# Will this change to a Trainium2 kernel pass its check?

The kernel runs 3 model parts in a row (fnetb, mingru, cerebras) on the 8 cores of one Trainium2 chip. It is written with Tile and Bass and kept as a source tree under src/, which a build step joins into one file. The check builds it, runs it in the instruction-level simulator with the race detector on, and compares the outputs with a reference. The source before the change passes.

## The change

~~~diff
--- a/src/cerebras/dense.py
+++ b/src/cerebras/dense.py
@@ -16,12 +16,13 @@
     c.act.by(c.ACT.activation(mem["hidden3"][:, f, :], bank[:, 0:128], GELU, bias=c.columns.col(UP_BIAS, f), scale=1.0))
     ring.done(c, 4 + f % 4, c.act)
     return c.act.n
-def down(core, f, ready):
-    c, counts = core, []
-    w = c.stream.use(f"cd{f}")
-    wait(c.PE, c.act, ready)
+def down(core, chunks, ready):
+    c, counts, w = core, [], [core.stream.by_name[f"cd{f}"].tensor for f in range(6)]
+    c.stream.use(*(f"cd{f}" for f in chunks))
     for b in range(4):
-        ins = c.PE.matmul(c.bank[b][:, 0:384], lhsT=c.mem["hidden3"][:, f, :], rhs=w[:, 384 * b : 384 * b + 384], start=f == 0, stop=f == 5, skip_group_check=True)
+        for f in chunks:
+            wait(c.PE, c.act, ready[f])
+            ins = c.PE.matmul(c.bank[b][:, 0:384], lhsT=c.mem["hidden3"][:, f, :], rhs=w[f][:, 384 * b : 384 * b + 384], start=f == 0, stop=f == 5, skip_group_check=True)
         counts.append(c.pe.by(ins))
     return counts
 def shares(core, ready):
@@ -30,9 +31,8 @@
     for f in range(6):
         hidden.append(up(c, f, ready))
         if f >= 2:
-            down(c, f - 2, hidden[f - 2])
-    down(c, 4, hidden[4])
-    counts = down(c, 5, hidden[5])
+            down(c, (f - 2,), hidden)
+    counts = down(c, (4, 5), hidden)
     c.stream.free(*(f"{n}{k}" for n in ("cu", "cd") for k in range(6)))
     c.holds(c.pe, *c.names("h2_t", "hidden3"), *c.bank)
     c.holds(c.act, *c.names("hidden3", "cols"))
--- a/src/cerebras/finish.py
+++ b/src/cerebras/finish.py
@@ -6,7 +6,7 @@
     wait(c.DVE, c.pe, summed)
     v = c.dve.by(c.DVE.tensor_tensor(mem["y_own"][:], c.bank[4][:, 0:192], mem["x_own"][:], op=A.add))
     wait(c.POOL, c.dve, v)
-    c.links.to_root(2, lambda r: gather[:, 192 * r : 192 * r + 192], lambda r: mem["y_own"][:])
+    c.links.to_root(c.links.root[2][0], lambda r: gather[:, 192 * r : 192 * r + 192], mem["y_own"][:])
     c.holds(c.dve, *c.names("x_own", "y_own"), c.bank[4])
     c.holds(c.pool, mem["y_own"], gather)
 
--- a/src/cerebras/heads.py
+++ b/src/cerebras/heads.py
@@ -2,42 +2,44 @@
 from src.common import ring
 from src.common.ready import nudge
 from src.common.tick import wait
-from src.cerebras.config import Q_BIAS
+from src.cerebras.config import K_BIAS, Q_BIAS
+A = mybir.AluOpType
 IDENTITY = mybir.ActivationFunctionType.Identity
 def of_head(ap, i):
     return ap.rearrange("p (b h) -> p h b", h=3)[:, i]
 def query(core, ready):
+    c, mem = core, core.mem
+    wait(c.ACT, c.pe, product(c, "q", 2, ready))
+    for i in range(3):
+        ins = c.ACT.activation(of_head(mem["q_t"][:], i), c.bank[2][:, 64 * i : 64 * i + 64], IDENTITY, bias=c.columns.col(Q_BIAS, i), scale=1.0)
+    c.act.by(ins)
+    c.holds(c.act, mem["q_t"], mem["cols"], c.bank[2])
+    return c.act.n
+def key(core, ready):
+    c, mem = core, core.mem
+    wait(c.DVE, c.pe, product(c, "k", 3, ready))
+    for i in range(3):
+        ins = c.DVE.tensor_scalar(of_head(mem["k_t"][:], i), c.bank[3][:, 64 * i : 64 * i + 64], c.columns.col(K_BIAS, i), None, op0=A.add)
+    c.dve.by(ins)
+    c.holds(c.dve, mem["k_t"], mem["cols"], c.bank[3])
+    return c.dve.n
+def product(core, n, bank, ready):
     c, mem, order = core, core.mem, list(ready)
-    w = c.stream.use(*(f"cq{k}" for k in range(3)))
+    w = c.stream.use(*(f"c{n}{k}" for k in range(3)))
     for i in range(3):
         for k in order:
             wait(c.PE, *ready[k])
             lhsT, first, last = w[k // 4][:, k % 4, 128 * i : 128 * i + 128], k == order[0], k == order[-1]
-            ins = c.PE.matmul(c.bank[2][:, 64 * i : 64 * i + 64], lhsT=lhsT, rhs=mem["h_t"][:, k, :], start=first, stop=last)
-            if i == 0 and not last:
+            ins = c.PE.matmul(c.bank[bank][:, 64 * i : 64 * i + 64], lhsT=lhsT, rhs=mem["h_t"][:, k, :], start=first, stop=last)
+            if n == "q" and i == 0 and not last:
                 nudge(c)
-    wait(c.ACT, c.pe, c.pe.by(ins))
-    c.stream.free(*(f"cq{k}" for k in range(3)))
-    for i in range(3):
-        ins = c.ACT.activation(of_head(mem["q_t"][:], i), c.bank[2][:, 64 * i : 64 * i + 64], IDENTITY, bias=c.columns.col(Q_BIAS, i), scale=1.0)
-    c.act.by(ins)
-    c.holds(c.pe, mem["h_t"], c.bank[2])
-    c.holds(c.act, mem["q_t"], mem["cols"], c.bank[2])
-    return c.act.n
-def key(core, half):
-    c, mem = core, core.mem
-    w = c.stream.use(*(f"ck{k}" for k in range(3)))
+    v = c.pe.by(ins)
+    c.stream.free(*(f"c{n}{k}" for k in range(3)))
+    c.holds(c.pe, mem["h_t"], c.bank[bank])
+    return v
+def value(core, half):
+    c, mem, out = core, core.mem, ring.take(core, 4)[:, 0:384]
     wait(c.PE, c.dve, half)
-    for i in range(3):
-        for k in range(6):
-            lhsT = w[k // 2][:, k % 2, 128 * i : 128 * i + 128]
-            ins = c.PE.matmul(c.bank[3][:, 128 * i : 128 * i + 128], lhsT=lhsT, rhs=mem["h_half"][:, k, :], start=i == k == 0, stop=i == 2 and k == 5, skip_group_check=True)
-    v = c.pe.by(ins)
-    c.stream.free(*(f"ck{k}" for k in range(3)))
-    c.holds(c.pe, mem["h_half"], c.bank[3])
-    return v
-def value(core):
-    c, mem, out = core, core.mem, ring.take(core, 4)[:, 0:384]
     w = c.stream.use(*(f"cv{k}" for k in range(3)))
     wait(c.PE, *c.last.now)
     for k in range(6):
--- a/src/cerebras/intake.py
+++ b/src/cerebras/intake.py
@@ -31,13 +31,18 @@
         c.holds(tick, mem["h_t"], c.bank[h], mem["cols"])
     c.holds(c.pe, *c.names("rows_in", "ident"), c.bank[0], c.bank[1])
     return {j: ready[j] for i in range(3) for j in (i, 6 + i, 3 + i, 9 + i)}
-def flip_others(core, counts, ready):
-    c, mem, out, bank = core, core.mem, core.mem["h_half"], core.bank[0][:, 0:384].rearrange("p (i t) -> p i t", i=6)
+def others(core):
+    return core.bank[0][:, 0:384].rearrange("p (i t) -> p i t", i=6)
+def flip_others(core, counts):
+    c, mem, bank = core, core.mem, others(core)
     wait(c.PE, c.dve, counts[0])
     wait(c.PE, c.act, counts[1])
     for i in range(6):
         ins = c.PE.matmul(bank[:, i, :], lhsT=mem["rows_in"][64:128, 128 * i : 128 * i + 128], rhs=mem["ident"][64:128, 64:128], start=True, stop=True)
-    v = c.pe.by(ins)
+    c.holds(c.pe, *c.names("rows_in", "ident"), c.bank[0])
+    return c.pe.by(ins)
+def join_others(core, v, ready):
+    c, mem, out, bank = core, core.mem, core.mem["h_half"], others(core)
     waits(c.DVE, ready.values())
     c.DVE.tensor_copy(out[:, :, 0:64], mem["h_t"][:, bass.ds(c.places.first[6], 6), :])
     wait(c.DVE, c.pe, v)
@@ -46,7 +51,6 @@
     w = c.dve.by(c.DVE.tensor_tensor(scaled, bank, columns(GAIN), op=A.mult))
     wait(c.DVE, c.dve, w)
     w = c.dve.by(c.DVE.tensor_tensor(out[:, :, 64:128], scaled, columns(BIAS), op=A.add))
-    c.holds(c.pe, *c.names("rows_in", "ident"), c.bank[0])
     c.holds(c.dve, *c.names("h_t", "h_half", "gained", "cols"), c.bank[0])
     return w
 
--- a/src/cerebras/mix.py
+++ b/src/cerebras/mix.py
@@ -20,8 +20,7 @@
                 lhsT, rhs = mem["values"][:, q, 128 * s : 128 * s + 128], mem["weights_t"][:, s, 4 * q : 4 * q + 4]
                 c.PE.matmul(out[:, 4 * q : 4 * q + 4], lhsT=lhsT, rhs=rhs, start=q == s == 0, stop=False, skip_group_check=True)
     ins = new(c, spread)
-    c.marks["mixed"] = c.pe, c.pe.by(ins)
-    wait(c.DVE, *c.pe.now)
+    wait(c.DVE, c.pe, c.pe.by(ins))
     v = c.dve.by(c.DVE.tensor_copy(mem["mix_t"][:], out[:, 0:192]))
     c.holds(c.pe, *c.names("new_v", "spread", "values", "weights_t"), out)
     c.holds(c.dve, mem["mix_t"], out)
@@ -31,6 +30,7 @@
     waits(c.POOL, [c.links.sent.now, c.links.lent.now])
     wait(c.POOL, *c.links.ends.now)
     wait(c.POOL, c.dve, mixed)
-    c.links.gather(c.links.mix, mem["all_mix"][:], mem["mix_t"][:], settle=False)
+    c.links.gather(c.links.mix, mem["all_mix"][:], mem["mix_t"][:], settle=False, read=c.links.mix_sent)
+    c.marks["mix sent"] = c.links.mix_sent.now
     c.holds(c.pool, mem["mix_t"], mem["all_mix"])
 
--- a/src/cerebras/out.py
+++ b/src/cerebras/out.py
@@ -23,10 +23,10 @@
     wait(c.DVE, c.pe, summed)
     c.DVE.tensor_copy(x[:, 0:96].bitcast(BF), out)
     v = c.dve.by(c.DVE.bn_stats(x[:, 96:102], out))
-    c.marks["summed"] = c.dve, v
     c.dve.by(c.DVE.tensor_copy(mem["x_own"][:], out))
     wait(c.POOL, c.dve, v)
-    c.links.gather(c.links.x, mem["all_x"][:], x[:])
+    c.links.gather(c.links.x, mem["all_x"][:], x[:], read=c.links.x_sent)
+    c.marks["x sent"] = c.links.x_sent.now
     c.holds(c.dve, x, mem["x_own"], c.bank[0])
     c.holds(c.pool, x, mem["all_x"])
 
--- a/src/cerebras/pair.py
+++ b/src/cerebras/pair.py
@@ -1,32 +1,5 @@
 from src.common import ring
 from src.common.tick import wait
-from src.cerebras.config import K_BIAS
-from src.cerebras.heads import of_head
-from concourse import mybir
-A = mybir.AluOpType
-def own(bank):
-    return bank[:, 0:384].rearrange("p (i t) -> p i t", i=3)[:, :, 0:64]
-def send_key(core, k):
-    c, mem = core, core.mem
-    wait(c.DVE, c.pe, k)
-    piece = c.bank[3][:, 0:384].rearrange("p (i t) -> p i t", i=3)[:, :, 64:128]
-    v = c.dve.by(c.DVE.tensor_copy(mem["k_out"][:].rearrange("p (i t) -> p i t", i=3), piece))
-    wait(c.POOL, c.dve, v)
-    c.links.to_pair(c.links.keys, c.links.sent, mem["k_in"][:], mem["k_out"][:])
-    c.holds(c.dve, mem["k_out"], c.bank[3])
-    c.holds(c.pool, *c.names("k_in", "k_out"))
-def receive_key(core):
-    c, mem = core, core.mem
-    wait(c.PE, *c.links.keys.now)
-    wait(c.PE, *c.dve.now)
-    v = c.pe.by(c.PE.matmul(own(c.bank[3]), lhsT=mem["ident"][:], rhs=mem["k_in"][:].rearrange("p (i t) -> p i t", i=3), start=False, stop=True, skip_group_check=True))
-    wait(c.DVE, c.pe, v)
-    for i in range(3):
-        ins = c.DVE.tensor_scalar(of_head(mem["k_t"][:], i), own(c.bank[3])[:, i, :], c.columns.col(K_BIAS, i), None, op0=A.add)
-    c.holds(c.pe, *c.names("ident", "k_in"), c.bank[3])
-    c.dve.by(ins)
-    c.holds(c.dve, mem["k_t"], mem["cols"], c.bank[3])
-    return c.dve.n
 def send_value(core, v):
     c, mem = core, core.mem
     wait(c.ACT, c.pe, v)
--- a/src/cerebras/plan.py
+++ b/src/cerebras/plan.py
@@ -4,8 +4,8 @@
     "quarter": ("const", 6624, (128, 192), BF),
     "flipped_keys": ("keys", 0, (128, 192, 128), BF), "values": ("values", 0, (128, 48, 512), BF),
     "row_in": ("act", 16896, (128, 768), BF), "rows_in": ("act", 23040, (128, 768), BF), "stat_in": ("act", 39584, (128, 8), F32),
-    "h_half": ("act", 10240, (128, 6, 128), BF), "gained": ("act", 1536, (128, 384), F32), "k_out": ("act", 11776, (128, 192), BF),
-    "k_in": ("act", 18432, (128, 192), BF), "v_out": ("act", 23040, (128, 384), BF), "v_in": ("act", 21696, (64, 384), BF),
+    "h_half": ("act", 10240, (128, 6, 128), BF), "gained": ("act", 1536, (128, 384), F32),
+    "v_out": ("act", 23040, (128, 384), BF), "v_in": ("act", 18432, (64, 384), BF),
     "all_mix": ("act", 26112, (128, 8, 192), BF),
     "all_x": ("act", 18432, (128, 8, 102), F32), "x_sent": ("act", 29600, (128, 102), F32), "h_t": ("act", 3072, (128, 12, 64), BF), "q_t": ("act", 4608, (128, 192), BF),
     "k_t": ("act", 4992, (128, 192), BF), "qk": ("act", 5376, (128, 192), F32), "new_v": ("act", 36608, (64, 384), BF),
@@ -26,7 +26,7 @@
     return [(f"value{i}", source[:, 3 * i : 3 * i + 3, :], tensor, tensor[:, 3 * i : 3 * i + 3, :], key) for i in range(first, last)]
 def heads(ins):
     chunks = lambda name, c: ins[f"cerebras_w_{name}"].rearrange("(k c p) d -> k p c d", p=128, c=c)
-    return [(f"c{n}{k}", chunks(n, 2 * u)[k], (128, 2 * u, 384), u) for n, u in (("q", 2), ("k", 1), ("v", 1)) for k in range(3)]
+    return [(f"c{n}{k}", chunks(n, 2 * u)[k], (128, 2 * u, 384), u) for n, u in (("q", 2), ("k", 2), ("v", 1)) for k in range(3)]
 def dense(ins):
     up = ins["cerebras_w_up"].rearrange("(k c p) d -> k p c d", p=128, c=2)
     down = ins["cerebras_w_down"]
--- a/src/cerebras/scores.py
+++ b/src/cerebras/scores.py
@@ -2,19 +2,16 @@
 from src.common.tick import wait, waits
 from src.cerebras.keys import BANKS
 A = mybir.AluOpType
-def cached(core, keys, q, first, last):
+def cached(core, keys, q):
     c, mem = core, core.mem
     assert keys.n == BANKS
     wait(c.PE, c.act, q)
     for i in range(4, 8):
         waits(c.PE, c.evacuated[i])
-    for f in range(first, last):
+    for f in range(192):
         ins = c.PE.matmul(c.bank[1][:, f : f + 1], lhsT=mem["flipped_keys"][:, f, :], rhs=mem["q_t"][:, f : f + 1], start=True, stop=True)
+    wait(c.DVE, c.pe, c.pe.by(ins))
     c.holds(c.pe, *c.names("flipped_keys", "q_t"), c.bank[1])
-    return c.pe.by(ins)
-def copy(core, scored):
-    c, mem = core, core.mem
-    wait(c.DVE, c.pe, scored)
     v = c.dve.by(c.DVE.tensor_copy(mem["scores"][:], c.bank[1][:, 0:192]))
     c.holds(c.dve, mem["scores"], c.bank[1])
     return v
--- a/src/common/exchange.py
+++ b/src/common/exchange.py
@@ -20,11 +20,12 @@
         self.sent, self.lent, self.cast, self.read = (tick(n) for n in ("sent", "lent", "cast", "read"))
         self.pair, self.shared = ([tick(f"{n}{e}") for e in range(k)] for n, k in (("pair", 5), ("shared", 3)))
         self.ends, self.mix, self.x = (tick(n) for n in ("ends_in", "mix_in", "x_in"))
+        self.mix_sent, self.x_sent = tick("mix_sent"), tick("x_sent")
         self.shares = tick("shares_in")
         self.rows, self.stats, self.slices = (tick(n) for n in ("rows_in", "stats_in", "slices_in"))
-        self.others, self.keys, self.news = (tick(n) for n in ("others_in", "keys_in", "news_in"))
+        self.others, self.news = (tick(n) for n in ("others_in", "news_in"))
         self.hello = tick("hello")
-        self.root = [tick(f"root{i}") for i in range(3)]
+        self.root = [[tick(f"root{i}{h}") for h in range(2 if i == 1 else 1)] for i in range(3)]
         self.reads = dict.fromkeys(range(8), 0)
         self.waited = dict.fromkeys(range(8), 0)
     def to_pair(self, arrived, read, theirs, mine):
@@ -34,13 +35,13 @@
         arrived.arrives(16)
         read.arrives(16)
         return c.pool.by(c.POOL.nop())
-    def gather(self, arrived, theirs, mine, settle=True, pattern="R p f -> S p R f"):
-        c, G = self.core, self.core.POOL
-        G.remote_dma_broadcast_einops(theirs, mine, arrived.sem, self.cast.sem, repeat=pattern)
-        self.cast.arrives(G.remote_dma_broadcast_local_sem_inc)
+    def gather(self, arrived, theirs, mine, settle=True, pattern="R p f -> S p R f", read=None):
+        c, G, read = self.core, self.core.POOL, read or self.cast
+        G.remote_dma_broadcast_einops(theirs, mine, arrived.sem, read.sem, repeat=pattern)
+        read.arrives(G.remote_dma_broadcast_local_sem_inc)
         arrived.arrives(16)
         if settle:
-            wait(G, *self.cast.now)
+            wait(G, *read.now)
         c.pool.by(G.nop())
     def deal(self, arrived, theirs, mine):
         c, G = self.core, self.core.POOL
@@ -79,10 +80,10 @@
     def put_in_order(self, arrived, theirs, mine):
         send = lambda arm, rank: sum(self.transfer(arm, rank, arrived, theirs(rank % 2 ^ i), mine(rank, i)) for i in (0, 1))
         return self.arms(send, lambda rank: self.core.POOL.wait_ge(arrived.sem, 32))
-    def to_root(self, i, theirs, mine):
-        G, arrived = self.core.POOL, self.root[i]
-        send = lambda arm, rank: self.transfer(arm, 0, arrived, theirs(rank), mine(rank))
-        return self.arms(send, lambda rank: G.wait_ge(arrived.sem, 96) if rank == 0 else None)
+    def to_root(self, arrived, theirs, mine, ranks=range(8)):
+        G, count = self.core.POOL, 12 * len(ranks)
+        send = lambda arm, rank: self.transfer(arm, 0, arrived, theirs(rank), mine) if rank in ranks else 0
+        return self.arms(send, lambda rank: G.wait_ge(arrived.sem, count) if rank == 0 else None)
     def greet(self, after):
         c, t = self.core, self.core.mem["hello"]
         v = c.dve.by(c.DVE.memset(t[:, 0:8], 0.0))
--- a/src/common/stream.py
+++ b/src/common/stream.py
@@ -1,12 +1,12 @@
 from src.common.arena import REGION
 from src.common.tick import Tick, wait, waits
 UNIT, UNITS, DEPTH, DEEP = 1536, REGION["ring"][1] // 1536, 6, 9
-RUN, SHORT = 1536, 512
+RUN = 1536
 PART = 2048
-def cut(out, source, most):
+def cut(out, source):
     shape = out.shape
     n, d = (1, shape[1]) if len(shape) == 2 else shape[1:]
-    run = most if 2 * d > most else None
+    run = RUN if 2 * d > RUN else None
     if len(shape) == 2:
         k = -(-2 * d // PART)
         return [(out[:, i * d // k : (i + 1) * d // k], source[:, i * d // k : (i + 1) * d // k], run) for i in range(k)]
@@ -22,7 +22,7 @@
     def __init__(self, core):
         self.core, self.ticks = core, [Tick(core.tc, f"load{i}") for i in range(DEEP)]
         self.rows, self.loads, self.by_name, self.next, self.head, self.issued = [], [], {}, 0, 0, 0
-        self.flown, self.run, self.depth = [], RUN, DEPTH
+        self.flown, self.depth = [], DEPTH
         self.placed = {}
     def list(self, rows):
         for row in rows:
@@ -37,8 +37,6 @@
             self.rows.append(load)
             self.loads.append(load)
             self.by_name[name] = load
-    def cut_at(self, run):
-        self.run = run
     def keep(self, depth):
         self.depth = depth
     def pump(self):
@@ -61,7 +59,7 @@
         return True
     def fly(self, out, source, tensor, free):
         c, raised = self.core, []
-        for to, piece, run in cut(out, source, self.run):
+        for to, piece, run in cut(out, source):
             tick = self.ticks[len(self.flown) % DEEP]
             if len(self.flown) >= self.depth:
                 wait(c.SP, *self.flown[-self.depth])
--- a/src/main.py
+++ b/src/main.py
@@ -8,7 +8,7 @@
         "mingru_w_y": (None, PAIR), "mingru_w_u": (None, PAIR), "mingru_w_f": (None, PAIR), "mingru_b_u": (PAIR,),
         "mingru_b_f": (PAIR,), "mingru_w_o": (PAIR, None), "mingru_w_mgate": (None, PAIR), "mingru_w_mup": (None, PAIR),
         "mingru_w_mdown": (PAIR, None),
-        "cerebras_w_q": (None, GROUP), "cerebras_w_k": (PAIR, GROUP), "cerebras_w_v": (PAIR, GROUP), "cerebras_b_q": (GROUP,),
+        "cerebras_w_q": (None, GROUP), "cerebras_w_k": (None, GROUP), "cerebras_w_v": (PAIR, GROUP), "cerebras_b_q": (GROUP,),
         "cerebras_b_k": (GROUP,), "cerebras_b_v": (GROUP,), "cerebras_k_past": (PAIR, GROUP, None, None),
         "cerebras_v_past": (PAIR, GROUP, None, None), "cerebras_w_o": (None, ALL), "cerebras_b_o": (ALL,),
         "cerebras_w_up": (None, ALL), "cerebras_b_up": (ALL,), "cerebras_w_down": (ALL, None), "cerebras_b_down": (ALL,),
--- a/src/plan.py
+++ b/src/plan.py
@@ -1,7 +1,7 @@
 from src.cerebras import config as cerebras_config
 from src.cerebras import plan as cerebras
 from src.common import columns, consts, shared
-from src.common.stream import DEEP, DEPTH, RUN, SHORT
+from src.common.stream import DEEP, DEPTH
 from src.common.tick import wait
 from src.fnetb import config as fnetb_config
 from src.fnetb import plan as fnetb
@@ -29,7 +29,6 @@
     deep, shallow = (lambda: core.stream.keep(DEEP)), (lambda: core.stream.keep(DEPTH))
     rows += [*gates[1:3], shallow, *gates[3:], *keys(2, 4), *y, *o, *keys(4, 7), deep, *gated[:2], *early(0, 2), *keys(7, 10), *gated[2:], shallow]
     rows += [*keys(10, 14), *gated_down, deep, *early(2, 8), shallow, *keys(14, 16), *later(8, 12), ("block sent",), *heads[:2], ("rows sent",)]
-    rows += [*heads[2:], *later(12, 16), *dense[:6]]
-    rows += [("mixed",), lambda: core.stream.cut_at(SHORT), *dense[6:8], ("summed",), lambda: core.stream.cut_at(RUN), *dense[8:]]
+    rows += [*heads[2:], *later(12, 16), *dense[:7], ("mix sent",), *dense[7:8], ("x sent",), *dense[8:]]
     core.stream.list(rows)
 
--- a/src/schedule.py
+++ b/src/schedule.py
@@ -17,15 +17,16 @@
     plan.place(c)
     plan.stream(c)
     c.turned, c.keys, c.pairs, c.scanned = [], Keys(c), 0, [0, 0]
-    c.parts = [[c.nc.dram_tensor(f"gather{i}{n}", [256, 768], BF) for n in range(4)] for i in (0, 1)]
+    c.parts = [[c.nc.dram_tensor(f"gather{i}{h}", [4, 128, 768], BF) for h in (0, 1)] for i in (0, 1)]
     c.third = c.nc.dram_tensor("gather2", [128, 1536], BF)
     with c.section("all layers"):
         fnet_layer(c)
         gates_part(c)
         attention(c, hand_over(c, gated_part(c)))
         dense_part(c)
-    wide = lambda ap: ap.rearrange("(a b) d -> a (b d)", b=4)
-    stores = [(wide(outs[i][256 * n : 256 * n + 256, :]), wide(part[:, :])) for i, parts in enumerate(c.parts) for n, part in enumerate(parts)]
+    rows = lambda ap, h: ap.rearrange("(g h a b) d -> h g a (b d)", g=4, h=2, b=4)[h]
+    wide = lambda ap: ap.rearrange("g (a b) d -> g a (b d)", b=4)
+    stores = [(rows(outs[i][:, :], h)[g : g + 2], wide(part[g : g + 2])) for i, parts in enumerate(c.parts) for h, part in enumerate(parts) for g in (0, 2)]
     for some in (stores, [(outs[2][:, :], c.third[:, :])]):
         store(c, some)
 def store(c, pairs):
@@ -33,10 +34,10 @@
         if arm.logical % 8 == 0:
             for out, source in pairs:
                 c.SP.dma_start(out=out, in_=source)
-def send_rows(c, i, mine):
-    v = c.links.to_root(i, lambda r: c.parts[i][r // 2][128 * (r % 2) : 128 * (r % 2) + 128, :], mine)
+def send_rows(c, i, parities, t):
+    v = c.links.to_root(c.links.root[i][parities[0]], lambda r: c.parts[i][r % 2][r // 2], t[:], [r for r in range(8) if r % 2 in parities])
     c.rows_sent = (c.pool, v)
-    c.holds(c.pool, *c.names("keep", "rows"), *c.parts[i])
+    c.holds(c.pool, t, *(c.parts[i][h] for h in parities))
 def fnet_layer(c):
     consts.load(c)
     tables.load(c)
@@ -96,7 +97,7 @@
     flipped = flip(c, mem["xt1"], [(c.dve, norm.diagonal(c, counted))], mem["keep"], mem["diag"], mingru.GAIN)
     c.keys.flip("dddd")
     ready = sums.share(c, 1, mem["xt1"], flipped)
-    send_rows(c, 0, lambda r: mem["keep"][:])
+    send_rows(c, 0, (0, 1), mem["keep"])
     c.holds(c.dve, mem["keep"])
     c.holds(c.act, mem["keep"])
     preload(c, F.Sigmoid)
@@ -171,19 +172,16 @@
     normalized = intake.normalize(c, [c.links.others.now], slice(64, 128))
     warm(c, 6)
     q = heads.query(c, ready)
-    half = intake.flip_others(c, normalized, ready)
+    half = intake.flip_others(c, normalized)
     preload(c, F.Exp)
-    scores.cached(c, c.keys, q, 0, 48)
-    k = heads.key(c, half)
-    pair.send_key(c, k)
+    multiplied = scores.multiply(c, q, heads.key(c, ready))
+    half = intake.join_others(c, half, ready)
     residual(c)
-    scores.cached(c, c.keys, q, 48, 160)
-    multiplied = scores.multiply(c, q, pair.receive_key(c))
-    scored = scores.cached(c, c.keys, q, 160, 192)
+    send_rows(c, 1, (0,), mem["rows"])
+    scored = scores.cached(c, c.keys, q)
     new = scores.new(c, multiplied)
     c.stream.pump()
-    scored = scores.copy(c, scored)
-    shared = lambda: pair.send_value(c, heads.value(c))
+    shared = lambda: pair.send_value(c, heads.value(c, half))
     d, a, spread = weights.rows(c, scored, new, shared)
     ready = weights.columns(c, d, a)
     mixed = mix.whole(c, ready, spread, lambda: pair.receive_value(c))
@@ -193,7 +191,7 @@
 def dense_part(c):
     output.exchange(c, output.project(c))
     c.stream.pump()
-    c.holds(c.pool, *c.parts[0])
+    c.holds(c.pool, *c.parts[0], c.parts[1][0])
     a, d = sums.send(c, 4, blocks.product(c, 1, c.gated))
     c.second_read = [(c.act, a), (c.dve, d)]
     c.stream.pump()
@@ -202,10 +200,10 @@
     preload(c, F.Gelu_apprx_tanh)
     blocks.second(c)
     wait(c.POOL, *c.dve.now)
-    send_rows(c, 1, lambda r: c.mem["keep" if r % 2 else "rows"][:])
+    send_rows(c, 1, (1,), c.mem["keep"])
     warm(c, 12)
     dense.exchange(c, dense.shares(c, ready))
-    c.holds(c.pool, *c.parts[1])
+    c.holds(c.pool, c.parts[1][1])
     warm(c, 30)
     last.finish(c, dense.total(c), c.third)
 
~~~

## Review

The change moves the key product to full weights, splits root send 1 by parity, replaces two stream marks and moves v_in to byte 18432. What stands before the first root send in src/schedule.py, and who fills rows?

~~~text
$ cat -n src/schedule.py | sed -n '80,159p'
80	        flipped = flip(c, xt, [(c.dve, d), (c.act, a)], c.mem["rows"], c.mem["ident"], gain, bias)
81	    else:
82	        flipped = flip(c, xt, [(c.dve, norm.diagonal(c, counted)), (c.act, c.kept)], keep, c.mem["diag"], gain)
83	    preload(c, function)
84	    warm(c, 12)
85	    return sums.share(c, e, xt, flipped)
86	def gates_part(c):
87	    mem = c.mem
88	    summed = sums.receive(c, 1)
89	    c.stream.pump()
90	    c.keys.flip("a")
91	    kept = finish.rows(c, norm.stats(c, norm.halves(c), fnetb.EPS, True, summed, quick=True))
92	    c.keys.flip("aaaaaa")
93	    counted = finish.mean_square(c, kept, mingru.EPS)
94	    c.keys.flip("a")
95	    warm(c, 26)
96	    flipped = flip(c, mem["xt1"], [(c.dve, norm.diagonal(c, counted))], mem["keep"], mem["diag"], mingru.GAIN)
97	    c.keys.flip("dddd")
98	    ready = sums.share(c, 1, mem["xt1"], flipped)
99	    send_rows(c, 0, lambda r: mem["keep"][:])
100	    c.holds(c.dve, mem["keep"])
101	    c.holds(c.act, mem["keep"])
102	    preload(c, F.Sigmoid)
103	    gates.forget_and_feed(c, mem["xt1"], 0, ready[0])
104	    begun = sides.begin(c, mem["xt1"])
105	    gates.forget_and_feed(c, mem["xt1"], 1, ready[1])
106	    joined = carry.join(c, scan.ends(c))
107	    sided = sides.end(c, mem["xt1"], begun)
108	    carry.exchange(c, joined)
109	    c.stream.pump()
110	    c.late = Late(c.ACT, c.rank_on_act)
111	    prepared = trail.prepare(c, sided)
112	    c.keys.flip("aaaaaaaa")
113	    received = carry.receive(c)
114	    c.keys.flip("aaaaa")
115	    counts = trail.trail(c, carry.combine(c, received), prepared)
116	    c.stream.pump()
117	    product = lambda s: out.product(c, s, "go", 6, lambda f: (c.dve, counts[s, f]), "out_bias")
118	    sums.send(c, 2, product(1))
119	    preload(c, F.Sqrt)
120	    product(0)
121	def gated_part(c):
122	    mem = c.mem
123	    c.keys.flip("adada")
124	    summed = sums.receive(c, 2)
125	    c.stream.pump()
126	    wait(c.ACT, *c.rows_sent)
127	    ready = turn_over(c, 2, summed, mingru.EPS, False, mem["xt0"], mingru.MLP_GAIN, keep=mem["keep"], idle=16, function=F.Silu)
128	    counts = gated.up(c, mem["xt0"], ready)
129	    preload(c, F.Sqrt)
130	    c.stream.pump()
131	    sums.send(c, 3, blocks.product(c, 0, counts), s=0)
132	    c.marks["block sent"] = c.sum_sent
133	    c.stream.pump()
134	    c.keys.flip("adadadadadadad")
135	    return counts
136	def hand_over(c, counts):
137	    summed = sums.receive(c, 3)
138	    rows = c.mem["rows"]
139	    a, d = sums.copy(c, 0, rows, [n for _, n in summed])
140	    c.gated = counts
141	    wait(c.POOL, *c.links.cast.now)
142	    wait(c.POOL, c.act, a)
143	    wait(c.POOL, c.dve, d)
144	    row_in, stat_in = c.mem["row_in"], c.mem["stat_in"][:, 0:4]
145	    own, other = (lambda t: lambda r: t[64 * (r % 2) : 64 * (r % 2) + 64]), (lambda t: lambda r: t[64 - 64 * (r % 2) : 128 - 64 * (r % 2)])
146	    c.marks["rows sent"] = c.pool, c.links.fan_out(c.links.rows, (row_in[0:64], own(rows[:])))
147	    c.stream.pump()
148	    counted = norm.stats(c, [rows[:, 0:384], rows[:, 384:768]], cerebras.EPS, True, [(c.act, a), (c.dve, d)], quick=True)
149	    wait(c.POOL, *counted[1])
150	    stat = c.mem["stat"][:, 0:4]
151	    c.links.fan_out(c.links.stats, (stat_in[0:64], own(stat)))
152	    v = c.links.fan_out(c.links.others, (row_in[64:128], other(rows[:])), (stat_in[64:128], other(stat)), await_=(c.links.rows, c.links.stats))
153	    c.holds(c.pool, *c.names("rows", "row_in", "stat", "stat_in"))
154	    c.holds(c.dve, rows)
155	    return v
156	def residual(c):
157	    x_slice, row_in = c.mem["x_slice"], c.mem["row_in"]
158	    wait(c.POOL, *c.links.others.now)
159	    columns = lambda r, i: row_in[64 * i : 64 * i + 64, 192 * (r % 4) : 192 * (r % 4) + 192]
~~~

Those lines showed that rows is filled by sums.copy in hand_over and that the first root send follows sums.share; the rest of attention and dense_part lies below line 159. Which waits and engines stand around residual, the blocks.second step and the second root send?

~~~text
$ cat -n src/schedule.py | sed -n '156,225p'
156	def residual(c):
157	    x_slice, row_in = c.mem["x_slice"], c.mem["row_in"]
158	    wait(c.POOL, *c.links.others.now)
159	    columns = lambda r, i: row_in[64 * i : 64 * i + 64, 192 * (r % 4) : 192 * (r % 4) + 192]
160	    c.sliced = c.links.put_in_order(c.links.slices, lambda h: x_slice[64 * h : 64 * h + 64, :], columns)
161	    c.holds(c.pool, row_in, x_slice)
162	def attention(c, arrived):
163	    mem = c.mem
164	    c.stream.pump()
165	    c.keys.flip("adad")
166	    assert c.keys.n == BANKS
167	    c.stream.pump()
168	    normalized = intake.normalize(c, [(c.pool, arrived)], slice(0, 64))
169	    warm(c, 8)
170	    ready = intake.flip(c, normalized)
171	    normalized = intake.normalize(c, [c.links.others.now], slice(64, 128))
172	    warm(c, 6)
173	    q = heads.query(c, ready)
174	    half = intake.flip_others(c, normalized, ready)
175	    preload(c, F.Exp)
176	    scores.cached(c, c.keys, q, 0, 48)
177	    k = heads.key(c, half)
178	    pair.send_key(c, k)
179	    residual(c)
180	    scores.cached(c, c.keys, q, 48, 160)
181	    multiplied = scores.multiply(c, q, pair.receive_key(c))
182	    scored = scores.cached(c, c.keys, q, 160, 192)
183	    new = scores.new(c, multiplied)
184	    c.stream.pump()
185	    scored = scores.copy(c, scored)
186	    shared = lambda: pair.send_value(c, heads.value(c))
187	    d, a, spread = weights.rows(c, scored, new, shared)
188	    ready = weights.columns(c, d, a)
189	    mixed = mix.whole(c, ready, spread, lambda: pair.receive_value(c))
190	    preload(c, F.Sqrt)
191	    mix.exchange(c, mixed)
192	    c.stream.pump()
193	def dense_part(c):
194	    output.exchange(c, output.project(c))
195	    c.stream.pump()
196	    c.holds(c.pool, *c.parts[0])
197	    a, d = sums.send(c, 4, blocks.product(c, 1, c.gated))
198	    c.second_read = [(c.act, a), (c.dve, d)]
199	    c.stream.pump()
200	    warm(c, 40)
201	    ready = widen.flip(c, widen.normalize(c))
202	    preload(c, F.Gelu_apprx_tanh)
203	    blocks.second(c)
204	    wait(c.POOL, *c.dve.now)
205	    send_rows(c, 1, lambda r: c.mem["keep" if r % 2 else "rows"][:])
206	    warm(c, 12)
207	    dense.exchange(c, dense.shares(c, ready))
208	    c.holds(c.pool, *c.parts[1])
209	    warm(c, 30)
210	    last.finish(c, dense.total(c), c.third)
~~~

The earlier lines showed hand_over's fan_out sends on c.pool but not the body of to_root. How do transfer and arms in src/common/exchange.py count, and which engine waits?

~~~text
$ cat -n src/common/exchange.py | sed -n '1,80p'
1	from concourse.libnrt import PhysicalAddress
2	from concourse.replica_groups import get_dma_mask_from_physical, logical_to_physical_core_id
3	from src.common.tick import Tick, wait
4	ARMS = 128
5	def route(arm, rank):
6	    there = PhysicalAddress.from_phys(logical_to_physical_core_id(arm.logical - arm.logical % 8 + rank))
7	    return dict(pid=there.pnc, routing_id=there.rid, dma_engine_mask=get_dma_mask_from_physical(arm.pa.phys, there.phys))
8	def engines(to):
9	    return bin(to["dma_engine_mask"]).count("1")
10	def share_out(arm, rank):
11	    to, narrow = route(arm, rank), min(route(arm, r)["dma_engine_mask"] for r in range(8))
12	    if to["dma_engine_mask"] != narrow:
13	        to["dma_engine_mask"] &= ~narrow
14	    assert engines(to) == 8, to
15	    return to
16	class Links:
17	    def __init__(self, core):
18	        tick = lambda name: Tick(core.tc, name, fresh=True)
19	        self.core = core
20	        self.sent, self.lent, self.cast, self.read = (tick(n) for n in ("sent", "lent", "cast", "read"))
21	        self.pair, self.shared = ([tick(f"{n}{e}") for e in range(k)] for n, k in (("pair", 5), ("shared", 3)))
22	        self.ends, self.mix, self.x = (tick(n) for n in ("ends_in", "mix_in", "x_in"))
23	        self.shares = tick("shares_in")
24	        self.rows, self.stats, self.slices = (tick(n) for n in ("rows_in", "stats_in", "slices_in"))
25	        self.others, self.keys, self.news = (tick(n) for n in ("others_in", "keys_in", "news_in"))
26	        self.hello = tick("hello")
27	        self.root = [tick(f"root{i}") for i in range(3)]
28	        self.reads = dict.fromkeys(range(8), 0)
29	        self.waited = dict.fromkeys(range(8), 0)
30	    def to_pair(self, arrived, read, theirs, mine):
31	        c = self.core
32	        for arm in c.POOL.switch_core_id(n=ARMS):
33	            c.POOL.remote_dma(theirs, mine, arrived.sem, read.sem, **route(arm, arm.logical % 8 ^ 1))
34	        arrived.arrives(16)
35	        read.arrives(16)
36	        return c.pool.by(c.POOL.nop())
37	    def gather(self, arrived, theirs, mine, settle=True, pattern="R p f -> S p R f"):
38	        c, G = self.core, self.core.POOL
39	        G.remote_dma_broadcast_einops(theirs, mine, arrived.sem, self.cast.sem, repeat=pattern)
40	        self.cast.arrives(G.remote_dma_broadcast_local_sem_inc)
41	        arrived.arrives(16)
42	        if settle:
43	            wait(G, *self.cast.now)
44	        c.pool.by(G.nop())
45	    def deal(self, arrived, theirs, mine):
46	        c, G = self.core, self.core.POOL
47	        G.remote_dma_broadcast_einops(theirs, mine, arrived.sem, self.cast.sem, rearrange="R p (S f) -> S p R f")
48	        self.cast.arrives(G.remote_dma_broadcast_local_sem_inc)
49	        arrived.arrives(16)
50	        wait(G, *self.cast.now)
51	        c.pool.by(G.nop())
52	    def arms(self, send, landed=None, settle=True):
53	        c, after = self.core, dict(self.reads)
54	        for arm in c.POOL.switch_core_id(n=ARMS):
55	            rank = arm.logical % 8
56	            after[rank] = self.reads[rank] + send(arm, rank)
57	            if landed:
58	                if settle and after[rank] > self.waited[rank]:
59	                    c.POOL.wait_ge(self.read.sem, after[rank])
60	                landed(rank)
61	        self.reads = after
62	        if landed and settle:
63	            self.waited = dict(after)
64	        return c.pool.by(c.POOL.nop())
65	    def transfer(self, arm, rank, arrived, theirs, mine, by=route):
66	        to = by(arm, rank)
67	        self.core.POOL.remote_dma(theirs, mine, arrived.sem, self.read.sem, **to)
68	        return engines(to)
69	    def fan_out(self, arrived, *pieces, await_=()):
70	        G, transfer = self.core.POOL, self.transfer
71	        def send(arm, rank):
72	            to = range(rank, 8, 2) if rank < 2 else ()
73	            return sum(transfer(arm, r, arrived, theirs, mine(r), share_out) for theirs, mine in pieces for r in to)
74	        def landed(rank):
75	            for tick in await_:
76	                G.wait_ge(tick.sem, 8)
77	        arrived.arrives(8 * len(pieces))
78	        return self.arms(send, landed if await_ else None, settle=False)
79	    def put_in_order(self, arrived, theirs, mine):
80	        send = lambda arm, rank: sum(self.transfer(arm, rank, arrived, theirs(rank % 2 ^ i), mine(rank, i)) for i in (0, 1))
~~~

Which tensors in the memory table of src/cerebras/plan.py lie at byte 18432, where v_in moves?

~~~text
$ cat -n src/cerebras/plan.py | sed -n '1,60p'
1	from src.common.arena import BF, F32
2	TENSORS = {
3	    "v_bias": ("const", 5440, (1, 384), BF), "o_bias": ("const", 6208, (1, 192), BF), "ones32": ("const", 6592, (128, 1), F32),
4	    "quarter": ("const", 6624, (128, 192), BF),
5	    "flipped_keys": ("keys", 0, (128, 192, 128), BF), "values": ("values", 0, (128, 48, 512), BF),
6	    "row_in": ("act", 16896, (128, 768), BF), "rows_in": ("act", 23040, (128, 768), BF), "stat_in": ("act", 39584, (128, 8), F32),
7	    "h_half": ("act", 10240, (128, 6, 128), BF), "gained": ("act", 1536, (128, 384), F32), "k_out": ("act", 11776, (128, 192), BF),
8	    "k_in": ("act", 18432, (128, 192), BF), "v_out": ("act", 23040, (128, 384), BF), "v_in": ("act", 21696, (64, 384), BF),
9	    "all_mix": ("act", 26112, (128, 8, 192), BF),
10	    "all_x": ("act", 18432, (128, 8, 102), F32), "x_sent": ("act", 29600, (128, 102), F32), "h_t": ("act", 3072, (128, 12, 64), BF), "q_t": ("act", 4608, (128, 192), BF),
11	    "k_t": ("act", 4992, (128, 192), BF), "qk": ("act", 5376, (128, 192), F32), "new_v": ("act", 36608, (64, 384), BF),
12	    "spread": ("act", 37376, (64, 3, 64), BF), "scores": ("act", 0, (128, 192), F32), "weights": ("act", 768, (64, 384), BF),
13	    "fourfold": ("act", 23040, (64, 3, 4, 128), BF), "weights_t": ("act", 34656, (128, 4, 192), BF), "mix_t": ("act", 36192, (128, 192), BF),
14	    "x_own": ("act", 37760, (128, 192), F32), "end_bias": ("act", 30368, (1, 192), BF),
15	    "x_slice": ("act", 30752, (128, 192), BF), "peak": ("act", 31136, (64, 16), F32), "y_own": ("act", 31200, (128, 192), BF),
16	    "wide_rows": ("act", 31584, (128, 1536), BF), "h2_t": ("act", 0, (128, 12, 128), BF), "hidden3": ("act", 3072, (128, 6, 128), BF),
17	    "shares": ("act", 6144, (128, 1536), BF), "came": ("act", 26112, (128, 8, 192), BF),
18	}
19	def by_fours(source):
20	    return source.rearrange("b h s e -> (b h s e)").rearrange("(q p x) -> p q x", p=128, x=512)
21	def keys(ins, first, last):
22	    source = by_fours(ins["cerebras_k_past"])
23	    return [(f"key{i}", source[:, 3 * i : 3 * i + 3, :], (128, 3, 512), 2) for i in range(first, last)]
24	def values(ins, tensor, first, last, key):
25	    source = by_fours(ins["cerebras_v_past"])
26	    return [(f"value{i}", source[:, 3 * i : 3 * i + 3, :], tensor, tensor[:, 3 * i : 3 * i + 3, :], key) for i in range(first, last)]
27	def heads(ins):
28	    chunks = lambda name, c: ins[f"cerebras_w_{name}"].rearrange("(k c p) d -> k p c d", p=128, c=c)
29	    return [(f"c{n}{k}", chunks(n, 2 * u)[k], (128, 2 * u, 384), u) for n, u in (("q", 2), ("k", 1), ("v", 1)) for k in range(3)]
30	def dense(ins):
31	    up = ins["cerebras_w_up"].rearrange("(k c p) d -> k p c d", p=128, c=2)
32	    down = ins["cerebras_w_down"]
33	    rows = [("co", ins["cerebras_w_o"].rearrange("(c p) d -> p c d", p=128), (128, 12, 192), 3)]
34	    return rows + [(f"cu{k}", up[k], (128, 2, 768), 2) for k in range(6)] + [(f"cd{k}", down[128 * k : 128 * k + 128, :], (128, 1536), 2) for k in range(6)]
~~~

The lines of src/common/exchange.py up to 80 gave put_in_order's start; the rest was cut. The question here is what to_root does below line 80 before the change.

~~~text
$ cat -n src/common/exchange.py | sed -n '79,110p'
79	    def put_in_order(self, arrived, theirs, mine):
80	        send = lambda arm, rank: sum(self.transfer(arm, rank, arrived, theirs(rank % 2 ^ i), mine(rank, i)) for i in (0, 1))
81	        return self.arms(send, lambda rank: self.core.POOL.wait_ge(arrived.sem, 32))
82	    def to_root(self, i, theirs, mine):
83	        G, arrived = self.core.POOL, self.root[i]
84	        send = lambda arm, rank: self.transfer(arm, 0, arrived, theirs(rank), mine(rank))
85	        return self.arms(send, lambda rank: G.wait_ge(arrived.sem, 96) if rank == 0 else None)
86	    def greet(self, after):
87	        c, t = self.core, self.core.mem["hello"]
88	        v = c.dve.by(c.DVE.memset(t[:, 0:8], 0.0))
89	        wait(c.POOL, c.dve, v)
90	        wait(c.POOL, *after)
91	        send = lambda arm, rank: self.transfer(arm, rank ^ 1, self.hello, t[:, 8:16], t[:, 0:8])
92	        self.arms(send, lambda rank: c.POOL.wait_ge(self.hello.sem, 16))
93	        c.holds(c.dve, t)
94	        c.holds(c.pool, t)
~~~

Before the change to_root waits for 96 on rank 0; it now waits for 12 per rank where engines(to) counts mask bits. The question is where lib defines get_dma_mask_from_physical.

~~~text
$ grep -rnE 'def get_dma_mask_from_physical|def logical_to_physical_core_id|def from_phys' lib
(library or docs, not printed)
~~~

The search of lib pointed to lib/concourse/libnrt.py line 702 for get_dma_mask_from_physical. The question is what mask it returns for two cores.

~~~text
$ cat -n lib/concourse/libnrt.py | sed -n '640,718p'
(library or docs, not printed)
~~~

The diff moves rows of the even ranks to an earlier root send and leaves keep of the odd ranks in the one after blocks.second. The question is what blocks.second writes, in which tiles, and which waits order it.

~~~text
$ cat -n src/mingru/blocks.py | sed -n '1,70p'
1	from concourse import bass, mybir
2	from src.common import sums
3	from src.common.tick import wait, waits
4	ADD = mybir.AluOpType.add
5	def mark_own(core):
6	    c, own, ident = core, core.mem["own"], core.mem["ident"]
7	    v = c.dve.by(c.DVE.memset(own[:], 0.0))
8	    wait(c.DVE, c.dve, v)
9	    c.dve.by(c.DVE.tensor_copy(own[:].rearrange("p b t -> p (b t)")[:, bass.ds(c.slots[0][0], 128)], ident[:]))
10	    c.holds(c.dve, own, ident)
11	def product(core, b, counts):
12	    c, mem = core, core.mem
13	    w, terms = c.stream.use(*(f"md{k}" for k in range(4))), []
14	    for f in range(8):
15	        rhs = lambda h, f=f: w[f // 2][:, f % 2, 384 * h : 384 * h + 384]
16	        terms.append((mem["hidden"][:, f, 128 * b : 128 * b + 128], rhs, (c.dve, counts[f // 2, 1])))
17	    terms.append((mem["own"][:, b, :], lambda h: mem["keep"][:, 384 * h : 384 * h + 384], c.owned))
18	    done = sums.product(c, b, terms)
19	    c.holds(c.pe, *c.names("hidden", "own", "keep"))
20	    if b:
21	        c.stream.free(*(f"md{k}" for k in range(4)))
22	    return done
23	def second(core):
24	    c, mem = core, core.mem
25	    wait(c.DVE, *c.links.pair[4].now)
26	    waits(c.DVE, c.second_read)
27	    c.dve.by(c.DVE.tensor_tensor(mem["keep"][:], mem["send"][:], mem["recv4"][:], op=ADD))
28	    c.holds(c.dve, *c.names("keep", "send", "recv4"))
~~~

Blocks.second writes keep from send and recv4, and does not touch rows. This look asks whether send_value and receive_value read v_in.

~~~text
$ cat -n src/cerebras/pair.py | sed -n '28,60p'
28	    c.holds(c.dve, mem["k_t"], mem["cols"], c.bank[3])
29	    return c.dve.n
30	def send_value(core, v):
31	    c, mem = core, core.mem
32	    wait(c.ACT, c.pe, v)
33	    a = c.act.by(c.ACT.copy(mem["v_out"][64:128, :], c.bank[4][64:128, 0:384]))
34	    wait(c.POOL, c.act, a)
35	    c.links.to_pair(c.links.news, c.links.sent, mem["v_in"][:], mem["v_out"][64:128, :])
36	    c.holds(c.act, mem["v_out"], c.bank[4])
37	    c.holds(c.pool, *c.names("v_in", "v_out"))
38	def receive_value(core):
39	    c, mem, out = core, core.mem, core.bank[4][0:64, 0:384]
40	    wait(c.PE, *c.links.news.now)
41	    wait(c.PE, *c.act.now)
42	    v = c.pe.by(c.PE.matmul(out, lhsT=mem["ident"][0:64, 0:64], rhs=mem["v_in"][:], start=False, stop=True, skip_group_check=True))
43	    wait(c.ACT, c.pe, v)
44	    c.act.by(c.ACT.copy(mem["new_v"][:], out))
45	    ring.done(c, 4, c.act)
46	    c.holds(c.pe, *c.names("ident", "v_in"), c.bank[4])
47	    c.holds(c.act, mem["new_v"])
48	    c.valued = c.act.n
~~~

The move of v_in onto all_x is closed if v_in is read before this core's mix leaves. This look asks in which order mix.whole calls receive, new and the copy to mix_t, and what mix.exchange waits for.

~~~text
$ cat -n src/cerebras/mix.py | sed -n '1,40p'
1	from src.common.tick import wait, waits
2	def new(core, spread):
3	    c, mem = core, core.mem
4	    wait(c.PE, c.dve, spread)
5	    wait(c.PE, c.act, c.valued)
6	    for i in range(3):
7	        to = c.bank[1][:, 0:192].rearrange("p (b h) -> p h b", h=3)[:, i]
8	        ins = c.PE.matmul(to, lhsT=mem["new_v"][:, 128 * i : 128 * i + 128], rhs=mem["spread"][:, i, :], start=False, stop=i == 2, skip_group_check=True)
9	    return ins
10	def whole(core, ready, spread, receive):
11	    c, mem, out = core, core.mem, core.bank[1]
12	    order = [(i, half) for half in (0, 1) for i in (0, 1, 2)] + [(i, half) for i in range(3, 16) for half in (0, 1)]
13	    for i, half in order:
14	        if (i, half) == (10, 0):
15	            receive()
16	        wait(c.PE, c.dve, ready[half])
17	        waits(c.PE, c.stream.placed[f"value{i}"])
18	        for q in range(3 * i, 3 * i + 3):
19	            for s in (2 * half, 2 * half + 1):
20	                lhsT, rhs = mem["values"][:, q, 128 * s : 128 * s + 128], mem["weights_t"][:, s, 4 * q : 4 * q + 4]
21	                c.PE.matmul(out[:, 4 * q : 4 * q + 4], lhsT=lhsT, rhs=rhs, start=q == s == 0, stop=False, skip_group_check=True)
22	    ins = new(c, spread)
23	    c.marks["mixed"] = c.pe, c.pe.by(ins)
24	    wait(c.DVE, *c.pe.now)
25	    v = c.dve.by(c.DVE.tensor_copy(mem["mix_t"][:], out[:, 0:192]))
26	    c.holds(c.pe, *c.names("new_v", "spread", "values", "weights_t"), out)
27	    c.holds(c.dve, mem["mix_t"], out)
28	    return v
29	def exchange(core, mixed):
30	    c, mem = core, core.mem
31	    waits(c.POOL, [c.links.sent.now, c.links.lent.now])
32	    wait(c.POOL, *c.links.ends.now)
33	    wait(c.POOL, c.dve, mixed)
34	    c.links.gather(c.links.mix, mem["all_mix"][:], mem["mix_t"][:], settle=False)
35	    c.holds(c.pool, mem["mix_t"], mem["all_mix"])
~~~

The other half of the v_in and all_x question is the remote core. This look asks whether output.project waits for the complete mix arrivals before x is sent.

~~~text
$ cat -n src/cerebras/out.py | sed -n '1,34p'
1	from src.common.arena import BF
2	from src.common.ready import warm
3	from src.common.tick import wait
4	def project(core):
5	    c, mem, out = core, core.mem, core.bank[0][:, 0:192]
6	    w = c.stream.use("co")
7	    wait(c.PE, c.pool, c.sliced)
8	    c.PE.matmul(out, lhsT=mem["ident"][:], rhs=mem["x_slice"][:], start=True, stop=False)
9	    c.PE.matmul(out, lhsT=mem["ones"][:], rhs=mem["o_bias"][:], start=False, stop=False)
10	    warm(c, 40)
11	    wait(c.PE, *c.links.mix.now)
12	    for head in range(12):
13	        g, i = divmod(head, 3)
14	        lhsT = mem["all_mix"][:, 2 * g : 2 * g + 2, :].rearrange("p r (b h) -> p h (r b)", h=3)[:, i]
15	        ins = c.PE.matmul(out, lhsT=lhsT, rhs=w[:, head, :], start=False, stop=head == 11)
16	    v = c.pe.by(ins)
17	    c.stream.free("co")
18	    c.holds(c.pe, *c.names("ident", "x_slice", "ones", "o_bias", "all_mix"), c.bank[0])
19	    return v
20	def exchange(core, summed):
21	    c, mem, x = core, core.mem, core.mem["x_sent"]
22	    out = c.bank[0][:, 0:192]
23	    wait(c.DVE, c.pe, summed)
24	    c.DVE.tensor_copy(x[:, 0:96].bitcast(BF), out)
25	    v = c.dve.by(c.DVE.bn_stats(x[:, 96:102], out))
26	    c.marks["summed"] = c.dve, v
27	    c.dve.by(c.DVE.tensor_copy(mem["x_own"][:], out))
28	    wait(c.POOL, c.dve, v)
29	    c.links.gather(c.links.x, mem["all_x"][:], x[:])
30	    c.holds(c.dve, x, mem["x_own"], c.bank[0])
31	    c.holds(c.pool, x, mem["all_x"])
~~~

Those lines showed that receive_value reads v_in on PE and new waits for c.valued before mix_t, and project waits for mix.now before x leaves. The even-rank send of rows now leaves during attention. Which lines in src write or read rows, diag or keep under their own names?

~~~text
$ grep -rnE '"(rows|keep|diag)"|\.rows_sent' src
src/schedule.py:38:    c.rows_sent = (c.pool, v)
src/schedule.py:39:    c.holds(c.pool, *c.names("keep", "rows"), *c.parts[i])
src/schedule.py:80:        flipped = flip(c, xt, [(c.dve, d), (c.act, a)], c.mem["rows"], c.mem["ident"], gain, bias)
src/schedule.py:82:        flipped = flip(c, xt, [(c.dve, norm.diagonal(c, counted)), (c.act, c.kept)], keep, c.mem["diag"], gain)
src/schedule.py:96:    flipped = flip(c, mem["xt1"], [(c.dve, norm.diagonal(c, counted))], mem["keep"], mem["diag"], mingru.GAIN)
src/schedule.py:99:    send_rows(c, 0, lambda r: mem["keep"][:])
src/schedule.py:100:    c.holds(c.dve, mem["keep"])
src/schedule.py:101:    c.holds(c.act, mem["keep"])
src/schedule.py:126:    wait(c.ACT, *c.rows_sent)
src/schedule.py:127:    ready = turn_over(c, 2, summed, mingru.EPS, False, mem["xt0"], mingru.MLP_GAIN, keep=mem["keep"], idle=16, function=F.Silu)
src/schedule.py:138:    rows = c.mem["rows"]
src/schedule.py:153:    c.holds(c.pool, *c.names("rows", "row_in", "stat", "stat_in"))
src/schedule.py:205:    send_rows(c, 1, lambda r: c.mem["keep" if r % 2 else "rows"][:])
src/common/norm.py:62:    c, st, diag = core, core.mem["stat"], core.mem["diag"]
src/common/norm.py:68:    c, st, rows, n = core, core.mem["stat" + of], core.mem["rows" + of], pieces[0].shape[1]
src/common/shared.py:4:    "send": ("act", 12288, (128, 768), BF), "rows": ("act", 13824, (128, 768), BF), "keep": ("act", 15360, (128, 768), BF),
src/common/shared.py:8:    "square_sums": ("act", 39552, (128, 2), F32), "diag": ("act", 13824, (128, 128), BF),
src/fnetb/finish.py:8:    wide, keep, gain, bias = c.names("wide", "keep", "gain_rows", "bias_rows")
src/fnetb/finish.py:25:        ins = c.ACT.activation(mem["rows"][:, at], mem["keep"][:, at], SQUARE, scale=768**-0.5, accum_out=total[:, h : h + 1])
src/fnetb/finish.py:29:    c.holds(c.act, *c.names("rows", "square_sums", "keep"))
src/mingru/blocks.py:17:    terms.append((mem["own"][:, b, :], lambda h: mem["keep"][:, 384 * h : 384 * h + 384], c.owned))
src/mingru/blocks.py:19:    c.holds(c.pe, *c.names("hidden", "own", "keep"))
src/mingru/blocks.py:27:    c.dve.by(c.DVE.tensor_tensor(mem["keep"][:], mem["send"][:], mem["recv4"][:], op=ADD))
src/mingru/blocks.py:28:    c.holds(c.dve, *c.names("keep", "send", "recv4"))
src/mingru/out.py:9:        terms.append((mem["ident"][:], lambda h: mem["keep"][:, 384 * h : 384 * h + 384], None))
src/mingru/out.py:16:        c.holds(c.pe, *c.names("ident", "keep"), *(c.names(bias, "ones") if bias else ()))
~~~

Those lines showed no write to rows under its own name after hand_over other than through tuple or helper lines. The even ranks' arrivals at rank 0 stay open. How does the changed kernel come out?

## Verdict

1. The change gives each core the full key product, so the key exchange goes; it splits root send 1 by parity, moves v_in to 18432, delays join_others and adds mix_sent and x_sent.
2. v_in (18432 to 19200) lies under all_x. The PE read (pair.py 42), the ACT copy, mix.py 5 and mix_t precede this core's mix; out.py 11 waits for all mixes before x leaves. This point is closed.
3. rows: POOL waits for both copies (schedule.py 142 and 143); blocks.second writes keep. Stores follow the c.parts holds.
4. x settles on x_sent. mix_t's bytes get no later tenant in the table.
5. Weightiest, open: rank 0 waits for 12 x 4 = 48 per parity, where 96 covered eight. The mask is computed from the rid and the SE of both cores (libnrt.py 690 to 694); if ranks r and r^1 share both, each parity likely gives half. How ranks map to physical cores was not read, but such a pairing is likely, so the kernel likely passes.

Forecast: passes.

## The check

~~~text
tile_stack_fnetb_mingru_cerebras.py: 53 modules, 1861 lines
Relative error of output 0 in the simulator: 3.646e-03
Relative error of output 1 in the simulator: 6.559e-03
Relative error of output 2 in the simulator: 7.590e-03
1 passed
~~~

## What the pass rests on

The result showed a pass with relative errors below 1e-2. The wait on half in value now stands between join_others on DVE and the PE reads of h_half. Does src/cerebras/weights.py make PE wait on DVE before it calls the value product?

~~~text
$ cat -n src/cerebras/weights.py | sed -n '1,60p'
1	from concourse import mybir
2	from src.common import softmax
3	from src.common.tick import wait
4	from src.cerebras.config import SCALE
5	A = mybir.AluOpType
6	COPY = mybir.ActivationFunctionType.Copy
7	def rows(core, scored, new, meanwhile):
8	    c, mem, peak = core, core.mem, core.mem["peak"]
9	    wait(c.PE, c.dve, scored)
10	    for i in range(3):
11	        lhsT = mem["scores"][:].rearrange("p (b h) -> p h b", h=3)[:, i]
12	        ins = c.PE.transpose(c.bank[3][0:64, 128 * i : 128 * i + 128], lhsT, mem["ident32"][:])
13	    v = c.pe.by(ins)
14	    ready = [(c.pe, v), (c.pe, new)]
15	    r = softmax.exponentials(c, c.bank[3][0:64, 0:384], c.bank[2][0:64, 0:3], mem["weights"], peak, ready, SCALE)
16	    meanwhile()
17	    wait(c.DVE, c.dve, r)
18	    wait(c.ACT, c.dve, r)
19	    out, source = mem["fourfold"], mem["weights"][:].rearrange("p (i s n) -> p i s n", i=3, s=4)
20	    for i in range(3):
21	        to = out[:, i].rearrange("p s (f n) -> p s f n", f=4)
22	        inp = source[:, i].unsqueeze(2).broadcast_to([64, 4, 4, 32])
23	        if i == 2:
24	            a = c.act.by(c.ACT.activation(to, inp, COPY, scale=peak[:, 6 + i : 7 + i]))
25	        else:
26	            d = c.dve.by(c.DVE.tensor_scalar(to, inp, peak[:, 6 + i : 7 + i], None, op0=A.mult))
27	    w = c.dve.by(c.DVE.tensor_tensor(peak[:, 12:15], peak[:, 9:12], peak[:, 6:9], op=A.mult))
28	    wait(c.DVE, c.dve, w)
29	    for i in range(3):
30	        s = c.dve.by(c.DVE.tensor_scalar(mem["spread"][:, i, :], mem["ident"][0:64, 0:64], peak[:, 12 + i : 13 + i], None, op0=A.mult))
31	    c.holds(c.pe, *c.names("scores", "ident32"), c.bank[3])
32	    c.holds(c.act, mem["weights"], peak, out, c.bank[3])
33	    c.holds(c.dve, mem["weights"], peak, out, *c.names("spread", "ident"), c.bank[2], c.bank[3])
34	    return d, a, s
35	def columns(core, d, a):
36	    c, mem, counts = core, core.mem, []
37	    wait(c.PE, c.dve, d)
38	    wait(c.PE, c.act, a)
39	    mask = mem["quarter"][:].unsqueeze(1).broadcast_to([128, 2, 192])
40	    for half, bank in enumerate((c.bank[0], c.bank[3])):
41	        for s in (0, 1):
42	            for i in range(3):
43	                to = bank[:, 192 * s : 192 * s + 192].rearrange("p (b h) -> p h b", h=3)[:, i]
44	                ins = c.PE.matmul(to, lhsT=mem["fourfold"][:, i, 2 * half + s, :], rhs=mem["ident"][0:64, 0:64], start=True, stop=True)
45	        wait(c.DVE, c.pe, c.pe.by(ins))
46	        out = mem["weights_t"][:, 2 * half : 2 * half + 2, :]
47	        counts.append(c.dve.by(c.DVE.tensor_tensor(out, bank[:, 0:384].rearrange("p (s f) -> p s f", s=2), mask, op=A.mult)))
48	    c.holds(c.pe, *c.names("fourfold", "ident"), c.bank[0], c.bank[3])
49	    c.holds(c.dve, *c.names("weights_t", "quarter"), c.bank[0], c.bank[3])
50	    return counts
~~~

This look opens the changed heads.py to ask how value orders its waits and PE reads of h_half.

~~~text
$ cat -n src/cerebras/heads.py | sed -n '28,60p'
28	    w = c.stream.use(*(f"c{n}{k}" for k in range(3)))
29	    for i in range(3):
30	        for k in order:
31	            wait(c.PE, *ready[k])
32	            lhsT, first, last = w[k // 4][:, k % 4, 128 * i : 128 * i + 128], k == order[0], k == order[-1]
33	            ins = c.PE.matmul(c.bank[bank][:, 64 * i : 64 * i + 64], lhsT=lhsT, rhs=mem["h_t"][:, k, :], start=first, stop=last)
34	            if n == "q" and i == 0 and not last:
35	                nudge(c)
36	    v = c.pe.by(ins)
37	    c.stream.free(*(f"c{n}{k}" for k in range(3)))
38	    c.holds(c.pe, mem["h_t"], c.bank[bank])
39	    return v
40	def value(core, half):
41	    c, mem, out = core, core.mem, ring.take(core, 4)[:, 0:384]
42	    wait(c.PE, c.dve, half)
43	    w = c.stream.use(*(f"cv{k}" for k in range(3)))
44	    wait(c.PE, *c.last.now)
45	    for k in range(6):
46	        ins = c.PE.matmul(out, lhsT=mem["h_half"][:, k, :], rhs=w[k // 2][:, k % 2, :], start=k == 0, stop=k == 5, skip_group_check=True)
47	        if k == 0:
48	            c.PE.matmul(out[0:64], lhsT=mem["ones"][:, 0:64], rhs=mem["v_bias"][:], start=False, stop=False, skip_group_check=True)
49	    v = c.pe.by(ins)
50	    c.stream.free(*(f"cv{k}" for k in range(3)))
51	    c.holds(c.pe, *c.names("h_half", "ones", "v_bias"), c.bank[4])
52	    return v
~~~

This look opens src/common/ring.py to ask whether ring.take, which value now calls before it waits on half, itself makes PE wait on a DVE count.

~~~text
$ cat -n src/common/ring.py | sed -n '1,12p'
1	from src.common.tick import waits
2	def take(core, i):
3	    waits(core.PE, core.evacuated[i])
4	    return core.bank[i]
5	def done(core, i, tick):
6	    core.evacuated[i] = [tick.now]
7	    core.holds(tick, core.bank[i])
~~~

The weights lines showed that rows makes PE wait for scored, a DVE count after join_others, so half in value is also covered there; ring.take waits only on evacuated counts. What does the check say when DVE reads the key product in bank 3 without the wait in key?

The wait of key in src/cerebras/heads.py guards the whole new key product: DVE adds the bias from c.bank[3] into k_t, and the former pair exchange is gone. It is the one wait that key itself gives DVE. Without the wait the three tensor_scalar reads can run while PE is still at the query, and PE later writes bank 3 with nothing ordering it against them.

~~~diff
--- a/src/cerebras/heads.py
+++ b/src/cerebras/heads.py
@@ -17,7 +17,7 @@
     return c.act.n
 def key(core, ready):
     c, mem = core, core.mem
-    wait(c.DVE, c.pe, product(c, "k", 3, ready))
+    product(c, "k", 3, ready)
     for i in range(3):
         ins = c.DVE.tensor_scalar(of_head(mem["k_t"][:], i), c.bank[3][:, 64 * i : 64 * i + 64], c.columns.col(K_BIAS, i), None, op0=A.add)
     c.dve.by(ins)
~~~

The build should pass, and the run should stop with a RaceCondition from the race detector, likely on PSUM bank 3, between the key reads of DVE and the key matmuls of PE.

~~~text
tile_stack_fnetb_mingru_cerebras.py: 53 modules, 1861 lines
E   concourse.bass_interp.WorkerRaceCondition: Worker process crashed during simulation: 1 (exit code 1), 2 (exit code 1), 4 (exit code 1), 5 (exit code 1), 6 (exit code 1), 7 (exit code 1)
E   Worker 1 raised bass_rust.PsumBankConflict: PSUM bank conflict (core 0): PE WRITE(bank3) and the earlier DVE READ(bank3) both use PSUM bank 3, partitions 0-31, and nothing orders them: the earlier instruction is DVE instruction #178 and engine PE is only synchronized with DVE instructions through #175. Two engines may not access one 2048-byte PSUM bank within the same 32-partition quadrant at the same time, reads included and whether or not their bytes overlap (here partitions 0-127 on DVE and 0-127 on PE): the bank is one single-ported RAM per partition and the hardware does not arbitrate. On trn2 the NEFF runs to completion and NRT reports TRAINIUM_NC_ERROR_TYPE_PSUM_COLLISION (NRT_EXEC_COMPLETED_WITH_ERR, code 1004), a colliding read can return corrupted data and a colliding Activation or DVE write is mostly dropped; measured for every pairing of a PE write, an Activation read or write and a DVE read or write in one block, clean across quadrants and across banks. Order the two with a semaphore wait, or put them on different banks. (neuron-cc's scheduler fences such pairs, in a
E   Prior Instruction I-6462 : DVE TensorScalarPtr out=[dt.bfloat16@timed_kernel/k_t_166_set+2:[[192, 128], [3, 64]]] in=[dt.float32@bank3_set+128:[[512, 128], [1, 64]], dt.float32@timed_kernel/cols_99_set+77:[[112, 128], [1, 1]]] op0=AluOpType.add reverse0=False op1=AluOpType.bypass reverse1=False apply_transpose=False is_tensor_scalar_addr=False is_scalar_tensor_tensor=False is_tensor_tensor_scan=False negate_second_output=False  update:S[dve]++1 layer=timed_kernel
E   Current Instruction I-6424 :  PE Matmult wait:S[load6]>=256 out=[dt.float32@bank3_set:[[512, 128], [1, 64]]] in=[dt.bfloat16@timed_kernel/h_t_164_set:[[768, 128], [1, 64]], dt.bfloat16@timed_kernel/ck0_5280_set:[[1536, 128], [1, 128]]] start_tensor_calc=True stop_tensor_calc=False tile_size=(128, 128) tile_position=(0, 0)  layer=timed_kernel
E   Prior READ AP: PhysicalAccessPattern(ap=[[512, 128], [1, 64]], offset=128, dtype=dt.float32, dynamic_ap_info=None, memref='bank3', memsetref='bank3_set', shape_register=None, bass_ap=None)
E   Current WRITE AP: PhysicalAccessPattern(ap=[[512, 128], [1, 64]], offset=0, dtype=dt.float32, dynamic_ap_info=None, memref='bank3', memsetref='bank3_set', shape_register=None, bass_ap=None)
E   Prior Instruction Traceback:
E     File "test_sim_stack_fnetb_mingru_cerebras.py", line 1161, in test_tile_stack_fnetb_mingru_cerebras
E       _rtest()
E     File "test_sim_stack_fnetb_mingru_cerebras.py", line 867, in test_tile_stack_fnetb_mingru_cerebras
E       _ret = tile_stack_fnetb_mingru_cerebras_kernel(tc, ins, outs)
E     File "src/main.py:17, in tile_stack_fnetb_mingru_cerebras_kernel
E       schedule__run(tc, ins, outs)
E     File "src/schedule.py:25, in schedule__run
E       schedule__attention(c, schedule__hand_over(c, schedule__gated_part(c)))
E     File "src/schedule.py:177, in schedule__attention
E       multiplied = cerebras_scores__multiply(c, q, cerebras_heads__key(c, ready))
E     File "src/cerebras/heads.py:22, in cerebras_heads__key
E       ins = c.DVE.tensor_scalar(cerebras_heads__of_head(mem["k_t"][:], i), c.bank[3][:, 64 * i : 64 * i + 64], c.columns.col(cerebras_config__K_BIAS, i), None, op0=cerebras_heads__A.add)
E   Current Instruction Traceback:
E     File "test_sim_stack_fnetb_mingru_cerebras.py", line 1161, in test_tile_stack_fnetb_mingru_cerebras
E       _rtest()
E     File "test_sim_stack_fnetb_mingru_cerebras.py", line 867, in test_tile_stack_fnetb_mingru_cerebras
E       _ret = tile_stack_fnetb_mingru_cerebras_kernel(tc, ins, outs)
E     File "src/main.py:17, in tile_stack_fnetb_mingru_cerebras_kernel
E       schedule__run(tc, ins, outs)
E     File "src/schedule.py:25, in schedule__run
E       schedule__attention(c, schedule__hand_over(c, schedule__gated_part(c)))
E     File "src/schedule.py:177, in schedule__attention
E       multiplied = cerebras_scores__multiply(c, q, cerebras_heads__key(c, ready))
E     File "src/cerebras/heads.py:20, in cerebras_heads__key
E       cerebras_heads__product(c, "k", 3, ready)
E     File "src/cerebras/heads.py:33, in cerebras_heads__product
E       ins = c.PE.matmul(c.bank[bank][:, 64 * i : 64 * i + 64], lhsT=lhsT, rhs=mem["h_t"][:, k, :], start=first, stop=last)
E   (The other workers' errors are in this exception's `raised`, and on stderr.)
1 failed
~~~

## Why

In src/cerebras/heads.py, product, as key calls it, fills bank 3 with PE matmuls, and key makes DVE wait for the PE count that product returns before it adds the bias into k_t. The changed kernel passed with this wait. With that wait taken out, worker 1 raised PsumBankConflict: a PE matmul write of bank 3 (line 33) and an earlier DVE read in key (line 22), with nothing to order them. The runs do not isolate the other parts, such as the count of 48 per parity in root send 1 or v_in at byte 18432 under all_x.

In these runs the DVE reads of the key product in bank 3 held where DVE waited for the count of the PE matmuls that filled it, and failed where that wait was removed.

Read before the verdict: src/schedule.py:80-159, src/schedule.py:156-225, src/common/exchange.py:1-80, src/cerebras/plan.py:1-60, src/common/exchange.py:79-110, lib/concourse/libnrt.py:640-718, src/mingru/blocks.py:1-70, src/cerebras/pair.py:28-60, src/cerebras/mix.py:1-40, src/cerebras/out.py:1-34.
